# Will this change to a Trainium2 kernel pass its check?

The kernel runs 3 model parts in a row (nomic, lumina, bloom560) on the 8 cores of one Trainium2 chip. It is written with Tile and Bass and kept as a source tree under src/, which a build step joins into one file. The check builds it, runs it in the instruction-level simulator with the race detector on, and compares the outputs with a reference. The source before the change passes.

## The change

~~~diff
--- a/src/bloom/flow.py
+++ b/src/bloom/flow.py
@@ -5,7 +5,7 @@
     for _ in range(n):
         yield
 def layer(core, exchange, parts_came, next_came):
-    yield from pause(16)
+    yield from pause(20)
     yield from b_qkv.gather_x(core, parts_came, next_came[1])
     yield from b_qkv.project(core)
     b_att.bias(core)
--- a/src/common/heads.py
+++ b/src/common/heads.py
@@ -4,4 +4,6 @@
     return (3 * g + 1) // 2, ((3 * g - 1) // 2, 64)
 def columns(odd):
     return odd * 64, 128 - odd * 128
+def xored(value, constant):
+    return ((value + (constant & 2)) & 2) + ((value + (constant & 1)) & 1)
 
--- a/src/lumina/attention.py
+++ b/src/lumina/attention.py
@@ -1,5 +1,4 @@
 from src.common.attention import Attention, constants
-from src.common.heads import head_slots
 from src.lumina.config import BLOCK, T, UNIT
 def surround(core, exchange, after):
     t = core.t
@@ -17,14 +16,14 @@
     t = core.t
     def moves(which, slots):
         def of(r):
-            pair, (tile, row) = head_slots(r)
             out = []
             for s in slots:
                 cols = slice(BLOCK * s, BLOCK * (s + 1))
                 if which == "A":
-                    out.append((r ^ s, t["l_mixT"][:, pair, :], t["l_mixA"][:, cols]))
+                    out.append((r ^ s, t["l_mixT"][:, s if s > 3 else 8 + s, :], t["l_mixA"][:, cols]))
                 else:
-                    out.append((r ^ s, t["l_mixT"][row:row + 64, tile, :], t["l_mixB"][:, cols]))
+                    row = 64 * (r % 2)
+                    out.append((r ^ s, t["l_mixT"][row:row + 64, s // 2, :], t["l_mixB"][:, cols]))
             return out
         return of
     return [exchange.post("l_mix_b", moves("B", range(8)), [scaled[1]]), exchange.post("l_mix_far", moves("A", range(4, 8)), [scaled[3]]),
--- a/src/lumina/ffn.py
+++ b/src/lumina/ffn.py
@@ -57,7 +57,7 @@
     mark = two_halves(core, core.side.next(), NEXT, [t["l_hidb"][:, m, :] for m in range(EARLY)],
                       lambda cols: [units["d", m // 2][:, m % 2, cols] for m in range(EARLY)], t["l_bpart"])
     return exchange.post("l_bparts", lambda r: [(to, t["l_bparts"][NEXT * r:NEXT * (r + 1), :], t["l_bpart"][:, :]) for to in range(8)], [mark])
-PIECES = ((0, 512), (512, 512), (1024, 256), (1280, 256))
+PIECES = ((0, 512), (512, 512), (1024, 384), (1408, 128))
 def _down(core, units, which, cols, ps, between):
     t = core.t
     for m in range(0, FT, 4):
--- a/src/lumina/flow.py
+++ b/src/lumina/flow.py
@@ -37,10 +37,7 @@
     att.run()
     core.banks.unwide(att.wide)
     arrived = l_att.send(core, exchange, att.scaled)
-    core.warm(core.banks.slot[7], 12)
     b_cache.values(core, core.now())
-    for m in arrived:
-        m.left.wait(v)
     x2 = l_out.project(core, arrived)
     marks = l_out.normalize(core, x2)
     came, next_came = l_out.share(core, exchange, marks)
--- a/src/lumina/inputs.py
+++ b/src/lumina/inputs.py
@@ -1,5 +1,5 @@
 from concourse import bass
-from src.common.heads import columns
+from src.common.heads import columns, xored
 from src.lumina.config import KD, MODS
 def vectors(core):
     ins, p = core.ins, core.params
@@ -8,9 +8,8 @@
     for name, low, high in (("l_gain0", "q", "q"), ("l_gain1", "k", "k"), ("l_gain2", "q", "k")):
         p.halves(name, ins[f"lumina_g_{low}n"], ins[f"lumina_g_{high}n"])
 def tables(core):
-    g, h = core.pid >> 1, core.pid
     for s in range(8):
-        block = ((h + s % 2) & 1) * 4 + ((g + 2 * (s // 4)) & 2) + ((g + s // 2 % 2) & 1)
+        block = ((core.pid + s % 2) & 1) * 4 + xored(core.pid >> 1, s // 2)
         for n, name in enumerate(("lumina_cos", "lumina_sin")):
             core.stream.load("l_tables", core.t["l_cs"][:, n, s, :], core.ins[name][bass.ds(block * 128, 128), :])
 def modulation(core):
@@ -24,9 +23,9 @@
     for at, name, first, n in ((0, "q", pair, 128), (128, "k", pair, 128), (256, "q", single, 64), (320, "k", single, 64),
                                (384, "v", pair, 128), (512, "v", single, 64)):
         load("l_wraw", w[:, :, at:at + n], views[name][:, :, bass.ds(first, n)])
-def weights(core, name, source, after, pieces=2):
-    out, view = core.t[name], core.ins[source].rearrange("(k p) c -> p k c", p=128)
-    n = out.shape[1] // pieces
-    for i in range(pieces):
-        core.stream.load(name, out[:, n * i:n * (i + 1), :], view[:, n * i:n * (i + 1), :], after)
+def out_projection(core, after):
+    tiles = [3 * xored(core.pid >> 1, g) + 1 for g in range(4)]
+    tiles += [3 * xored(core.pid >> 1, s // 2) + 2 * ((core.pid + s % 2) & 1) for s in (4, 5, 6, 7, 0, 1, 2, 3)]
+    for k, tile in enumerate(tiles):
+        core.stream.load("l_wo", core.t["l_wo"][:, k, :], core.ins["lumina_w_o"][bass.ds(tile * 128, 128), :], after)
 
--- a/src/lumina/out_proj.py
+++ b/src/lumina/out_proj.py
@@ -6,14 +6,20 @@
 def project(core, arrived):
     t, pe, v = core.t, core.nc.tensor, core.nc.vector
     core.stream.need(pe, "l_wo")
+    quarters = [slice(QUARTER * q, QUARTER * (q + 1)) for q in range(4)]
+    banks = [core.banks.slot[q].take(pe)[:, 0:QUARTER] for q in range(4)]
+    for marks, ks in ((arrived[:1], range(4)), (arrived[1:2], range(4, 8))):
+        for m in marks:
+            m.wait(pe)
+        for ps, cols in zip(banks, quarters):
+            accumulate(core, ps, [(t["l_mixT"][:, k, :], t["l_wo"][:, k, cols]) for k in ks], start=ks[0] == 0, stop=False)
+    arrived[2].wait(pe)
     for m in arrived:
-        m.wait(pe)
+        m.left.wait(v)
     tmp = Ring(Slot(t["l_gated"][:, i, :]) for i in range(2))
-    for q in range(4):
-        cols = slice(QUARTER * q, QUARTER * (q + 1))
+    for q, (ps, cols) in enumerate(zip(banks, quarters)):
         bank = core.banks.slot[q]
-        ps = bank.take(pe)[:, 0:QUARTER]
-        done = core.pe.by(accumulate(core, ps, [(t["l_mixT"][:, k, :], t["l_wo"][:, k, cols]) for k in range(KD)]))
+        done = core.pe.by(accumulate(core, ps, [(t["l_mixT"][:, k, :], t["l_wo"][:, k, cols]) for k in range(8, KD)], start=False))
         done.wait(v)
         slot = tmp.next()
         slot.take(v)
--- a/src/nomic/flow.py
+++ b/src/nomic/flow.py
@@ -100,7 +100,7 @@
     core.kt_ready = [b_cache.turn(core, banks, two) for two in range(8)][-2:]
     core.stream.hold(far)
     core.l_units.load(7, [fed, *lefts])
-    l_in.weights(core, "l_wo", "lumina_w_o", core.kt_ready, 4)
+    l_in.out_projection(core, core.kt_ready)
     core.l_units.load(2, [*core.kt_ready, *lefts])
     return (own, *near), far, y_came
 
--- a/src/nomic/out_proj.py
+++ b/src/nomic/out_proj.py
@@ -7,20 +7,22 @@
 def project(core, arrived):
     t, pe, c = core.t, core.nc.tensor, core.c
     core.stream.need(pe, "n_wo", "n_x_own")
-    for m in arrived:
+    tiles = []
+    for n, (rows, at, name) in enumerate(ROWS):
+        for j in range(2):
+            tiles.append((rows, at, slice(HALF * j, HALF * (j + 1)), name, core.banks.slot[2 * n + j].take(pe)[0:rows, 0:HALF]))
+    def add(ks, **kw):
+        for rows, at, cols, _, ps in tiles:
+            accumulate(core, ps, [(t["n_mixT"][:, k, at:at + rows], t["n_wo"][:, k, cols]) for k in ks], start=False, **kw)
+            yield core.pe.by(core.last_matmul)
+    for rows, at, cols, name, ps in tiles:
+        accumulate(core, ps, [(c["ident"][0:rows, 0:rows], t[f"n_x_{name}"][0:rows, cols])], stop=False)
+    arrived[0].wait(pe)
+    list(add((1, 4), stop=False))
+    for m in arrived[1:]:
         m.wait(pe)
-    out = []
-    for n, (rows, at, name) in enumerate(ROWS):
-        halves = []
-        for j in range(2):
-            cols = slice(HALF * j, HALF * (j + 1))
-            bank = core.banks.slot[2 * n + j]
-            ps = bank.take(pe)[0:rows, 0:HALF]
-            accumulate(core, ps, [(c["ident"][0:rows, 0:rows], t[f"n_x_{name}"][0:rows, cols])], stop=False)
-            accumulate(core, ps, [(t["n_mixT"][:, k, at:at + rows], t["n_wo"][:, k, cols]) for k in range(KD)], start=False)
-            halves.append(ps)
-        out.append((halves, core.pe.by(core.last_matmul)))
-    return out
+    marks = list(add((0, 2, 3, 5)))
+    return [([tiles[2 * n][4], tiles[2 * n + 1][4]], marks[2 * n + 1]) for n in range(2)]
 def normalize(core, tiles):
     t, v, pe = core.t, core.nc.vector, core.nc.tensor
     ready = []
~~~

## Review

The diff reorders the tiles of l_mixT and l_wo and moves the left waits of the l_mix posts into src/lumina/out_proj.py. Where are l_mixT, l_mixA, l_mixB, l_wo, n_mixT and n_wo placed in memory, written and read, and who calls head_slots, weights and PIECES?

~~~text
$ grep -rnE 'l_mix|l_wo\b|"l_wo|n_mixT|n_wo|head_slots|weights\(|PIECES|l_gated' src
src/bloom/cache.py:27:def weights(core, after):
src/schedule.py:10:from src.lumina.ffn import PIECES
src/schedule.py:28:    for q, (_, n) in enumerate(PIECES):
src/schedule.py:45:        for q, (first, n) in enumerate(PIECES):
src/common/glu.py:28:    halves = [(ps[32 * j:32 * j + rows, :], weights(slice(512 * j, 512 * (j + 1)))) for j in range(2)]
src/common/heads.py:1:def head_slots(g):
src/nomic/flow.py:103:    l_in.weights(core, "l_wo", "lumina_w_o", core.kt_ready, 4)
src/nomic/inputs.py:36:    load("n_wo", t["n_wo"][:, :, :], ins["nomic_w_o"].rearrange("(k p) c -> p k c", p=128))
src/nomic/plan.py:10:    w.take("n_wo", [128, KD, D], BF16, (N_PREP, N_OUT))
src/nomic/plan.py:24:    a.take("n_mixT", [128, KD, BLOCK], BF16, (N_ATT, N_OUT))
src/nomic/attention.py:2:from src.common.heads import head_slots
src/nomic/attention.py:22:            pair, (tile, row) = head_slots(g)
src/nomic/attention.py:27:                    out.append((2 * i + h, t["n_mixT"][:, pair, :], t["n_mixA"][:, cols]))
src/nomic/attention.py:29:                    out.append((2 * i + h, t["n_mixT"][row:row + 64, tile, :], t["n_mixB"][:, cols]))
src/nomic/out_proj.py:9:    core.stream.need(pe, "n_wo", "n_x_own")
src/nomic/out_proj.py:20:            accumulate(core, ps, [(t["n_mixT"][:, k, at:at + rows], t["n_wo"][:, k, cols]) for k in range(KD)], start=False)
src/lumina/flow.py:11:from src.lumina.ffn import PIECES
src/lumina/flow.py:52:    b_cache.weights(core, [*core.now(), y_came.left])
src/lumina/flow.py:62:    for q in range(len(PIECES)):
src/lumina/inputs.py:27:def weights(core, name, source, after, pieces=2):
src/lumina/plan.py:14:    Region(core, WO, F2, (L_QKV, L_OUT)).take("l_wo", [128, KD, D], BF16)
src/lumina/plan.py:32:    o.take("l_gated", [128, 2, D // 4], F32)
src/lumina/plan.py:33:    Region(core, o.at, S, (L_FIN, L_FIN)).take("l_gated_y", [128, 512], F32)
src/lumina/plan.py:62:    a.take("l_mixA", [128, T], BF16)
src/lumina/plan.py:63:    a.take("l_mixB", [64, T], BF16)
src/lumina/plan.py:64:    Region(core, F1 + 3072, WO, (L_QKV, L_OUT)).take("l_mixT", [128, KD, BLOCK], BF16)
src/lumina/fold.py:17:            self._weights(m - self.FIRST - 1)
src/lumina/fold.py:18:    def _weights(self, k):
src/lumina/finish.py:3:from src.lumina.ffn import PIECES
src/lumina/finish.py:7:    first, n = PIECES[q]
src/lumina/finish.py:13:    slot = core.l_gated_y
src/lumina/attention.py:2:from src.common.heads import head_slots
src/lumina/attention.py:13:        return t["l_mixA"][64 * h:64 * (h + 1), cols] if h < 2 else t["l_mixB"][:, cols]
src/lumina/attention.py:20:            pair, (tile, row) = head_slots(r)
src/lumina/attention.py:25:                    out.append((r ^ s, t["l_mixT"][:, pair, :], t["l_mixA"][:, cols]))
src/lumina/attention.py:27:                    out.append((r ^ s, t["l_mixT"][row:row + 64, tile, :], t["l_mixB"][:, cols]))
src/lumina/attention.py:30:    return [exchange.post("l_mix_b", moves("B", range(8)), [scaled[1]]), exchange.post("l_mix_far", moves("A", range(4, 8)), [scaled[3]]),
src/lumina/attention.py:31:            exchange.post("l_mix_near", moves("A", range(4)), [scaled[5]])]
src/lumina/ffn.py:36:    core.l_gated_y = Slot(t["l_gated_y"])
src/lumina/ffn.py:60:PIECES = ((0, 512), (512, 512), (1024, 256), (1280, 256))
(44 lines in all)
~~~

The grep placed l_mixT at F1 + 3072 and l_wo at WO in src/lumina/plan.py lines 64 and 14, and l_gated_y at line 33; PIECES is used in src/schedule.py, src/lumina/flow.py and src/lumina/finish.py. What are the extents, addresses and phases of those tiles, and which tiles lie beside them?

~~~text
$ cat -n src/lumina/plan.py | sed -n '1,80p'
1	from src.common.arena import Region
2	from src.common.core import BF16, F32
3	from src.common.layout import END, F1, F2, FFN_STATE, KEYS, P, P_FOLDED, P_MOD, P_TABLES, P_WORK, S, W, WO
4	from src.common.norms import Moments
5	from src.common.stages import L_ATT, L_FFN, L_FIN, L_OUT, L_QKV, N_ATT, N_FFN, N_FIN, N_OUT, N_PREP, N_QKV
6	from src.lumina.config import BLOCK, D, EARLY, FT, HEADS, KD, KX, MODS, NEXT, PAIR, T
7	def place(core, low):
8	    w = Region(core, W, W + 9 * 6144, (L_QKV, L_FFN))
9	    for i in range(9):
10	        w.take(f"l_kept{i}" if i < 2 else f"l_unit{i - 2}", [128, 3072], BF16)
11	    w = Region(core, FFN_STATE + 18432, F2, (L_FFN, L_FFN))
12	    for i in range(7, 10):
13	        w.take(f"l_unit{i}", [128, 3072], BF16)
14	    Region(core, WO, F2, (L_QKV, L_OUT)).take("l_wo", [128, KD, D], BF16)
15	    Region(core, P, P_FOLDED, (N_PREP, N_FFN)).take("l_wraw", [128, KD, 3 * 64 * HEADS], BF16)
16	    Region(core, P_FOLDED, P_MOD, (N_FFN, L_QKV)).take("l_wf", [128, KX, 3 * 64 * HEADS], BF16)
17	    Region(core, P_MOD, P_TABLES, (N_PREP, N_OUT)).take("l_wmod", [128, KD, MODS * 128], BF16)
18	    low.take("l_cs", [128, 2, T // 128, 32], BF16)
19	    e = Region(core, P_TABLES, S, (N_PREP, N_ATT))
20	    e.take("l_nat", [128, T // 128, 256], BF16)
21	    Region(core, P_TABLES, S, (N_FFN, L_OUT)).take("l_m2", [128, D], BF16)
22	    e.life = (N_QKV, L_QKV)
23	    e.take("l_tabT", [128, 2, T], BF16)
24	    low.take("l_m5", [128, D], BF16)
25	    Region(core, P_WORK, S, (N_FFN, N_FFN)).take("l_fold", [128, 2, 3 * 64 * HEADS], F32)
26	    Region(core, P_WORK, S, (N_FIN, N_FIN)).take("l_xn", [128, D // 2], BF16)
27	    Region(core, P_MOD, P_WORK, (N_FIN, L_QKV)).take("l_xnT", [128, 8, KX, BLOCK], BF16)
28	    core.t["l_rope_at"] = Region(core, P_WORK, P_TABLES, (L_QKV, L_QKV))
29	    core.t["l_att_at"] = Region(core, P_WORK, P_WORK + 10400, (L_ATT, L_ATT))
30	    o = Region(core, P_WORK, P_WORK + 10400, (L_OUT, L_OUT))
31	    o.take("l_xn2", [128, D], BF16)
32	    o.take("l_gated", [128, 2, D // 4], F32)
33	    Region(core, o.at, S, (L_FIN, L_FIN)).take("l_gated_y", [128, 512], F32)
34	    o.take("l_h2T_own", [128, KD, BLOCK], BF16, (L_OUT, L_FFN))
35	    e = Region(core, P + 16384, P_WORK, (L_OUT, L_FIN))
36	    e.take("l_h2b", [128, KD, NEXT], BF16)
37	    e.take("l_x2b", [128, 8, NEXT], F32)
38	    e.take("l_bparts", [128, 1024], BF16)
39	    e.take("l_x2b_own", [128, 8, NEXT], F32)
40	    e.take("l_h2b_own", [128, KD, NEXT], BF16)
41	    e.life = (L_FFN, L_FIN)
42	    e.take("l_hidb", [128, EARLY, NEXT], BF16)
43	    e.take("l_bpart", [NEXT, 1024], BF16)
44	    e.take("l_silu", [128, 2, PAIR + NEXT], BF16)
45	    core.t["spare"] = e
46	    s = Region(core, S, END, (N_PREP, L_FIN))
47	    s.take("l_scond", [128, KD], BF16)
48	    s.take("l_modc", [128, MODS], F32)
49	    s.take("l_modT", [128, 8, MODS], F32)
50	    s.take("l_plus", [128, 2, KD], F32)
51	    s.take("l_modb", [128, 8 * MODS], BF16)
52	    s.take("l_bias", [128, 2, 3], F32)
53	    s.take("l_vbias", [1, 64 * HEADS], BF16)
54	    s.take("l_ones", [1, 128], BF16)
55	    core.t["l_mo"] = [Moments(s, f"l_mo{i}", 4) for i in range(2)]
56	    core.t["small"] = s
57	    a = Region(core, F2, P, (L_QKV, L_ATT))
58	    a.take("l_KT", [128, HEADS, T], BF16)
59	    a.take("l_QT", [128, HEADS, T], BF16)
60	    a.take("l_V", [128, T // 128, HEADS, 128], BF16)
61	    a.life = (L_ATT, L_OUT)
62	    a.take("l_mixA", [128, T], BF16)
63	    a.take("l_mixB", [64, T], BF16)
64	    Region(core, F1 + 3072, WO, (L_QKV, L_OUT)).take("l_mixT", [128, KD, BLOCK], BF16)
65	    Region(core, F1 + 6144, WO, (L_QKV, L_ATT)).take("l_QA", [128, T], BF16)
66	    Region(core, W + 9 * 6144, KEYS, (L_QKV, L_ATT)).take("l_KA", [128, T], BF16)
67	    b = Region(core, F2, P, (L_OUT, L_FIN))
68	    b.take("l_x2", [128, D], F32)
69	    b.life = (L_OUT, L_FFN)
70	    b.take("l_h2T", [128, KD, BLOCK], BF16)
71	    b.take("l_H", [128, KD, PAIR + NEXT], BF16)
72	    g = Region(core, FFN_STATE, FFN_STATE + 18432, (L_FFN, L_FIN))
73	    g.take("l_rs", [128, D], BF16)
74	    g.take("l_y", [128, D], BF16)
75	    g.take("l_hidT", [128, FT, PAIR], BF16)
76	    g.take("l_part", [128, D], BF16)
~~~

The earlier grep showed exchange.post called at src/lumina/attention.py lines 30 and 31 with three l_mix posts, whose targets the change reorders. How does post turn the per-rank move lists into transfers, semaphore counts and waits, and what does the left attribute of its result order?

~~~text
$ cat -n src/common/exchange.py | sed -n '1,80p'
1	from concourse import bass
2	from src.common.sems import Mark
3	from src.common.topology import RANKS, address, die, engine_masks, rank_of
4	ROWS = 4
5	def _ones(masks):
6	    return sum(bin(m).count("1") for m in masks)
7	def _start(ap):
8	    return ap.start_partition() if str(ap.space).endswith("SB") or "SBUF" in str(ap.space) else 0
9	def _pieces(dst, src, engine, engines):
10	    at = (_start(dst) or _start(src)) // ROWS
11	    runs = sorted(range(engine, src.shape[0] // ROWS, engines), key=lambda j: ((at + j) >> 4, (at + j) & 7))
12	    first = len(runs) * engine // 16 % len(runs)
13	    return [([src[ROWS * j:ROWS * (j + 1)]], dst[ROWS * j:ROWS * (j + 1)]) for j in runs[first:] + runs[:first]]
14	class Post:
15	    def __init__(self, count, left, moves, after, near_only):
16	        self.count, self.left, self.after, self.near_only = count, left, after, near_only
17	        self.moves = [moves(r) for r in range(RANKS)]
18	        self._spread(16)
19	        if not self._even():
20	            self._spread(min(_ones([m]) for masks in self.masks for m in masks))
21	            assert self._even(), (self.came, self.own)
22	        count.n += max(self.came)
23	        left.n += max(self.own)
24	        self.mark = Mark(count, count.n)
25	        self.mark.left = Mark(left, left.n)
26	    def _spread(self, most):
27	        self.masks = [engine_masks(r, [(m[0], m[2].shape[0] // ROWS) for m in self.moves[r]], most, self.near_only) for r in range(RANKS)]
28	        self.own = [_ones(masks) for masks in self.masks]
29	        self.came = [0] * RANKS
30	        for moves, masks in zip(self.moves, self.masks):
31	            for (to, _, _), mask in zip(moves, masks):
32	                self.came[to] += _ones([mask])
33	    def _even(self):
34	        return len(set(self.came) - {0}) == 1 and len(set(self.own) - {0}) == 1
35	    def emit(self, pool, arm):
36	        r = rank_of(arm)
37	        for m in self.after:
38	            pool.wait_ge(m.count.sem, m.n)
39	        batch = []
40	        for (to, dst, src), mask in sorted(zip(self.moves[r], self.masks[r]), key=lambda m: die(m[0][0]) == die(r)):
41	            pa = address(arm, to)
42	            to_core = dict(rid=pa.rid, pnc=pa.pnc, write_sem=self.count.sem)
43	            if len(self.moves[r]) > 1:
44	                batch.append(bass.RemoteDMATransfer(dma_engine_mask=mask, srcs=[src], dsts=[bass.Dst(dst, **to_core)]))
45	                continue
46	            engines = [e for e in range(16) if mask >> e & 1]
47	            for i, e in enumerate(engines):
48	                pieces = [(s, [bass.Dst(d, **to_core)]) for s, d in _pieces(dst, src, i, len(engines))]
49	                batch.append(bass.RemoteDMATransfer(dma_engine_mask=1 << e, pieces=pieces))
50	        if batch:
51	            pool.remote_dma_fused(batch, local_sem=self.left.sem)
52	        else:
53	            pool.sem_inc(self.left.sem, max(self.own))
54	        if not self.came[r]:
55	            pool.sem_inc(self.count.sem, max(self.came))
56	class Chore:
57	    def __init__(self, count, build, after):
58	        self.count, self.build, self.after = count, build, after
59	        count.n += 1
60	        self.mark = Mark(count, count.n)
61	    def emit(self, pool, arm):
62	        for m in self.after:
63	            pool.wait_ge(m.count.sem, m.n)
64	        self.build(pool).then_inc(self.count.sem, 1)
65	class Exchange:
66	    def __init__(self, core):
67	        self.core, self.items = core, []
68	    def post(self, name, moves, after=(), near_only=False):
69	        p = Post(self.core.count(name), self.core.count(name + "_left"), moves, list(after), near_only)
70	        self.items.append(p)
71	        return p.mark
72	    def chore(self, build, after=()):
73	        c = Chore(self.core.pool, build, list(after))
74	        self.items.append(c)
75	        return c.mark
76	    def emit(self):
77	        pool = self.core.nc.gpsimd
78	        counts = {id(p.left): p.left for p in self.items if isinstance(p, Post)}
79	        for arm in pool.switch_core_id(n=256):
80	            for item in self.items:
~~~

The earlier grep showed l_mixA and l_mixB as the sources of the posts in src/lumina/attention.py. What do all lines of that file say of surround, of the order of scaled marks, of the banks that run uses, and of the wide bank that flow.py releases before project?

~~~text
$ cat -n src/lumina/attention.py | sed -n '1,60p'
1	from src.common.attention import Attention, constants
2	from src.common.heads import head_slots
3	from src.lumina.config import BLOCK, T, UNIT
4	def surround(core, exchange, after):
5	    t = core.t
6	    for view, value in constants(t["l_KT"], t["l_QT"], t["l_V"]):
7	        after = [exchange.chore(lambda pool, view=view, value=value: pool.memset(view, value), after)]
8	    return after[0]
9	def bound(core):
10	    t = core.t
11	    att = Attention(core, t["l_att_at"], t["l_att_at"], T, UNIT, T, rows_on_dve=False)
12	    def dest(h, cols):
13	        return t["l_mixA"][64 * h:64 * (h + 1), cols] if h < 2 else t["l_mixB"][:, cols]
14	    att.bind(t["l_KT"], t["l_QT"], t["l_KA"], t["l_QA"], t["l_V"], dest, core.banks.wide(0, 2), core.banks.ring(4, 5, 6), core.banks.slot[7])
15	    return att
16	def send(core, exchange, scaled):
17	    t = core.t
18	    def moves(which, slots):
19	        def of(r):
20	            pair, (tile, row) = head_slots(r)
21	            out = []
22	            for s in slots:
23	                cols = slice(BLOCK * s, BLOCK * (s + 1))
24	                if which == "A":
25	                    out.append((r ^ s, t["l_mixT"][:, pair, :], t["l_mixA"][:, cols]))
26	                else:
27	                    out.append((r ^ s, t["l_mixT"][row:row + 64, tile, :], t["l_mixB"][:, cols]))
28	            return out
29	        return of
30	    return [exchange.post("l_mix_b", moves("B", range(8)), [scaled[1]]), exchange.post("l_mix_far", moves("A", range(4, 8)), [scaled[3]]),
31	            exchange.post("l_mix_near", moves("A", range(4)), [scaled[5]])]
~~~

The diff removes core.warm, which used core.banks.slot[7], and the left waits from src/lumina/flow.py. What do the lines before and after project in that file do, and which tiles or banks do they touch between send, values, project and share?

~~~text
$ cat -n src/lumina/flow.py | sed -n '1,80p'
1	from src.bloom import attention as b_att
2	from src.bloom import cache as b_cache
3	from src.bloom import flow as bloom
4	from src.common.rope import Rope
5	from src.lumina import attention as l_att
6	from src.lumina import ffn as l_ffn
7	from src.lumina import finish as l_fin
8	from src.lumina import out_proj as l_out
9	from src.lumina import qkv as l_qkv
10	from src.lumina.config import EARLY, FT, UNIT
11	from src.lumina.ffn import PIECES
12	def layer(core, exchange, near, far, y_came):
13	    pe, v = core.nc.tensor, core.nc.vector
14	    for m in near:
15	        m.wait(pe)
16	    rope = Rope(core, core.t["l_rope_at"], UNIT, "pairs", core.banks.ring(0, 1), core.banks.ring(2, 3), core.banks.ring(4, 5))
17	    vring = core.banks.ring(6, 7)
18	    for chunk in range(2):
19	        if chunk:
20	            far.wait(pe)
21	        for i, kind in enumerate(("keys", "queries", "single")):
22	            rope.run(l_qkv.job(core, kind, chunk))
23	            if chunk == 0 or i:
24	                l_qkv.value(core, vring, 3 * chunk + i)
25	    rope.flush()
26	    l_qkv.value(core, vring, 3)
27	    for b in (6, 7):
28	        l_qkv.value(core, vring, b)
29	    core.warm(core.banks.slot[1], 4)
30	    core.dve.mark().wait(pe)
31	    core.l_padded.wait(pe)
32	    far.wait(v)
33	    att = l_att.bound(core)
34	    att.begin((1, 0))
35	    att.open()
36	    core.act.mark().wait(pe)
37	    att.run()
38	    core.banks.unwide(att.wide)
39	    arrived = l_att.send(core, exchange, att.scaled)
40	    core.warm(core.banks.slot[7], 12)
41	    b_cache.values(core, core.now())
42	    for m in arrived:
43	        m.left.wait(v)
44	    x2 = l_out.project(core, arrived)
45	    marks = l_out.normalize(core, x2)
46	    came, next_came = l_out.share(core, exchange, marks)
47	    ready = l_out.join(core, came, next_came)
48	    b_att.prepare(core)
49	    core.stream.hold(came)
50	    core.l_units.load(3, core.now())
51	    b_att.loads(core)
52	    b_cache.weights(core, [*core.now(), y_came.left])
53	    l_ffn.start(core)
54	    core.warm(core.banks.slot[7], 8)
55	    for m in (ready, *marks):
56	        m.wait(pe)
57	    l_ffn.hidden(core, core.l_units, range(EARLY))
58	    parts_came = l_ffn.early(core, exchange, core.dve.mark())
59	    steps = bloom.layer(core, exchange, parts_came, next_came)
60	    between = lambda: next(steps, None)
61	    hid = l_ffn.hidden(core, core.l_units, range(EARLY, FT), between)
62	    for q in range(len(PIECES)):
63	        bank, came = l_ffn.down(core, exchange, core.l_units, q, hid, between)
64	        l_fin.piece(core, exchange, q, bank, came)
65	    for _ in steps:
66	        pass
~~~

plan.py put l_x2 at F2 under l_KT and l_mixA after l_V, and Exchange.post gives each l_mix post its own count and left; attention.py showed posts after scaled[1], scaled[3] and scaled[5]. Flow.py showed unwide before send. The hazards are banks 0 to 3 taken before all arrivals, tile order against l_wo rows, left waits, bank 7 without warm, register arithmetic and PIECES widths. How do the Slot objects behind unwide carry waits?

~~~text
$ cat -n src/common/banks.py | sed -n '1,60p'
1	from concourse import mybir
2	from src.common.sems import Ring, Slot
3	F32, BF16 = mybir.dt.float32, mybir.dt.bfloat16
4	BANK = 512
5	class Banks:
6	    def __init__(self, nc):
7	        self.all = nc.alloc_psum_tensor("psum_all", [128, 8 * BANK], F32)
8	        self.slot = [Slot(self.all[:, BANK * b:BANK * (b + 1)]) for b in range(8)]
9	    def ring(self, *numbers):
10	        return Ring([self.slot[b] for b in numbers])
11	    def wide(self, *firsts):
12	        ring = Ring([Slot(self.pair(b)) for b in firsts])
13	        for slot, b in zip(ring.slots, firsts):
14	            slot.give(*self.slot[b].owed, *self.slot[b + 1].owed)
15	        return ring
16	    def unwide(self, ring):
17	        for slot, b in zip(ring.slots, (0, 2)):
18	            self.slot[b].give(*slot.owed)
19	            self.slot[b + 1].give(*slot.owed)
20	    def pair(self, b):
21	        return self.all[:, BANK * b:BANK * (b + 2)].rearrange("p (b c) -> p b c", b=2)
22	def half_words(view):
23	    return view.bitcast(BF16)
~~~

banks.py showed that unwide gives both banks under each wide slot the owed marks of that slot, so banks 0 to 3 carry marks into project. Still open are the identity of core.pid and the posts' rank, and the semantics of take, give, by, need and accumulate. Which lines define and use those?

~~~text
$ grep -rnE 'pid\b|def rank_of|xored|def (accumulate|by|take|give|load|need|hold|warm|wait|mark)\b|owed|last_matmul =|return \(3 \*|QUARTER =|KD, |^ROWS|arm\.' src
src/bloom/norm.py:18:    wide = lambda row: mom[:, row:row + 1, :].to_broadcast([128, KD, B])
src/bloom/norm.py:19:    column = lambda name: core.params.col(name, 0, KD).unsqueeze(2).to_broadcast([128, KD, B])
src/bloom/plan.py:5:from src.bloom.config import B, D, FT, KD, PAST
src/bloom/plan.py:10:    Region(core, P_WORK, P_WORK + 6144, (L_FFN, END)).take("b_wqkv", [128, KD, 384], BF16)
src/bloom/plan.py:12:    a.take("b_wu", [128, KD, 128 * FT], BF16)
src/bloom/plan.py:18:    c.take("b_wo", [128, KD, 128], BF16)
src/bloom/plan.py:24:    r.take("b_mixes", [128, KD, B], BF16)
src/bloom/plan.py:25:    r.take("b_ys", [128, KD, B], F32)
src/bloom/plan.py:26:    s.take("b_xT", [128, KD, B], BF16)
src/bloom/plan.py:27:    s.take("b_x", [128, KD, B], F32)
src/bloom/plan.py:28:    s.take("b_c", [128, KD, B], F32)
src/bloom/plan.py:29:    s.take("b_sq", [128, KD, B], F32)
src/bloom/plan.py:30:    s.take("b_h", [128, KD, B], BF16)
src/bloom/qkv.py:15:    gate = t["l_modT"][:, :, :].rearrange("p r m -> p (r m)")[:, 60:60 + KD].unsqueeze(2).to_broadcast([128, KD, B])
src/schedule.py:38:        core.pid, core.front_pid = nc.sync.partition_id(), nc.scalar.partition_id()
src/common/mm.py:1:def accumulate(core, out, pairs, start=True, stop=True, **kw):
src/common/mm.py:5:    core.last_matmul = inst
src/common/arena.py:21:    def take(self, name, shape, dtype, life=None):
src/common/core.py:31:    def warm(self, bank, n, columns=512):
src/common/banks.py:14:            slot.give(*self.slot[b].owed, *self.slot[b + 1].owed)
src/common/banks.py:18:            self.slot[b].give(*slot.owed)
src/common/banks.py:19:            self.slot[b + 1].give(*slot.owed)
src/common/stream.py:6:    def load(self, name, out, in_, after=()):
src/common/stream.py:15:    def hold(self, *marks):
src/common/stream.py:18:    def need(self, eng, *names):
src/common/consts.py:32:def load(core, region, epsilons, tables):
src/common/exchange.py:4:ROWS = 4
src/common/sems.py:4:    def wait(self, eng):
src/common/sems.py:9:    def by(self, inst, step=1):
src/common/sems.py:13:    def mark(self):
src/common/sems.py:15:    def wait(self, eng, n):
src/common/sems.py:22:        self.view, self.owed = view, []
src/common/sems.py:23:    def take(self, *engs):
src/common/sems.py:24:        for mark in self.owed:
src/common/sems.py:28:    def give(self, *marks):
src/common/sems.py:29:        self.owed = list(marks)
src/common/heads.py:4:    return (3 * g + 1) // 2, ((3 * g - 1) // 2, 64)
src/common/topology.py:16:def rank_of(arm):
src/common/topology.py:17:    return arm.logical % RANKS
src/common/topology.py:19:    logical = arm.logical - rank_of(arm) + rank
(87 lines in all)
~~~

The grep showed give replacing owed at src/common/sems.py line 29, and core.pid as a sync-engine partition id at src/schedule.py line 38. PIECES is also read at lines 28 and 45 of that file. What do those lines size from PIECES, and does the file tie the stream that loads l_wo to the sync engine of core.pid?

~~~text
$ cat -n src/schedule.py | sed -n '1,80p'
1	from concourse import mybir
2	from src.bloom import plan as b_plan
3	from src.common.arena import Region
4	from src.common.core import BF16, F32, Core
5	from src.common.exchange import Exchange
6	from src.common.layout import LOW, W
7	from src.common.stages import END, N_PREP
8	from src.lumina import flow as lumina
9	from src.lumina import plan as l_plan
10	from src.lumina.ffn import PIECES
11	from src.nomic import flow as nomic
12	from src.nomic import plan as n_plan
13	from src.nomic.config import D, T
14	def finished(core, done):
15	    act, fin = core.nc.scalar, core.count("fin")
16	    for m in (core.pe.mark(), core.dve.mark(), core.pool.mark(), *(c.mark() for name, c in core.counts.items() if name.endswith("_left"))):
17	        m.wait(act)
18	    fin.by(act.activation(core.t["done"][:, :], core.c["eps1e-05"][0:1, :], mybir.ActivationFunctionType.Copy))
19	    stored = {"b_out": core.dve.mark(), **{name: core.counts[name].mark() for name in core.dram}}
20	    for name, mark in stored.items():
21	        tensor = core.dram[name] if name in core.dram else core.t[name]
22	        done.setdefault((mark.count.sem, mark.n), []).append(tensor[:, :])
23	    done[fin.sem, fin.n] = [t[:] for t in core.arena.tensors if t is not core.t["b_out"]] + [core.banks.all[:, :]]
24	def run(tc, ins, outs):
25	    core = Core(tc, ins)
26	    nc = tc.nc
27	    core.dram["n_y0"] = nc.dram_tensor("n_y0", [T, D], BF16)
28	    for q, (_, n) in enumerate(PIECES):
29	        core.dram[f"l_y1{q}"] = nc.dram_tensor(f"l_y1{q}", [1024, n], BF16)
30	    region = Region(core, LOW, W, (N_PREP, END))
31	    core.t["done"] = region.take("done", [1, 1], F32)
32	    region.take("zeros", [128, 512], BF16)
33	    n_plan.place(core)
34	    l_plan.place(core, region)
35	    b_plan.place(core)
36	    exchange, done = Exchange(core), {}
37	    with tc.tile_critical(name="layers", done=done):
38	        core.pid, core.front_pid = nc.sync.partition_id(), nc.scalar.partition_id()
39	        nomic.begin(core, region)
40	        lumina.layer(core, exchange, *nomic.layer(core, exchange))
41	        exchange.emit()
42	        finished(core, done)
43	    with tc.If(nc.partition_id() == 0):
44	        nc.sync.dma_start(out=outs[0][:, :], in_=core.dram["n_y0"][:, :])
45	        for q, (first, n) in enumerate(PIECES):
46	            nc.sync.dma_start(out=outs[1][:, first:first + n], in_=core.dram[f"l_y1{q}"][:, :])
47	        nc.sync.dma_start(out=outs[2][:, :], in_=core.t["b_out"][:, :])
~~~

schedule.py sizes one DRAM tensor per piece from PIECES at lines 28 to 29, copies them out at lines 45 to 46 and takes core.pid on sync at line 38; these lines do not name the stream's engine. The diff has PE wait on nomic's arrived[0] and multiply tiles 1 and 4 ahead of tiles 0, 2, 3 and 5. Which post stands first in nomic's arrived, and which lines of src/nomic take banks or load n_x tiles?

~~~text
$ grep -rnE 'post\(|arrived|banks\.|bank\.|n_x_|need\(|ROWS =|ident|moves\(|near|far\b|normalize|halves, |stream\.|pid|\.give' src/nomic
src/nomic/flow.py:24:    core.stream.hold(after)
src/nomic/flow.py:36:    core.warm(core.banks.slot[4], 8)
src/nomic/flow.py:37:    core.ident_ready.wait(pe)
src/nomic/flow.py:38:    turn = core.banks.ring(6, 7)
src/nomic/flow.py:46:    rope = Rope(core, core.t["n_rope_at"], UNIT, "halves", core.banks.ring(0, 1), core.banks.ring(2, 3))
src/nomic/flow.py:47:    core.stream.need(pe, "w_kA", "w_qA", "w_B")
src/nomic/flow.py:49:    vring = core.banks.ring(4, 5)
src/nomic/flow.py:67:    core.banks.unwide(att.wide)
src/nomic/flow.py:68:    arrived = n_att.send(core, exchange, att.scaled)
src/nomic/flow.py:69:    core.warm(core.banks.slot[7], 6)
src/nomic/flow.py:70:    core.params.turn(core.banks.slot[4])
src/nomic/flow.py:74:    l_prep.turn(core, core.banks.ring(5, 6), core.dve.mark())
src/nomic/flow.py:75:    tiles = n_out.project(core, arrived)
src/nomic/flow.py:77:    marks = n_out.normalize(core, tiles)
src/nomic/flow.py:89:    y_main = n_fin.normalize(core, 0, MAIN, "main", *main)
src/nomic/flow.py:90:    own = l_hand.turn(core, core.banks.slot[4], l_hand.normalize(core, y_main))
src/nomic/flow.py:91:    near, far = l_hand.share(core, exchange, own)
src/nomic/flow.py:93:    y_rest = n_fin.normalize(core, 1, REST, "rest", *rest)
src/nomic/flow.py:94:    lefts = [main_came.left, rest_came.left, *(m.left for m in arrived)]
src/nomic/flow.py:96:    y_came = n_fin.gather(core, exchange, [y_main, y_rest, far])
src/nomic/flow.py:99:    banks = core.banks.ring(0, 1, 2, 3)
src/nomic/flow.py:101:    core.stream.hold(far)
src/nomic/flow.py:105:    return (own, *near), far, y_came
src/nomic/inputs.py:5:    t, load, pid = core.t, core.stream.load, core.pid
src/nomic/inputs.py:6:    sides = (pid & 1, (pid + 1) & 1)
src/nomic/inputs.py:10:            load(f"x{5 * side + i}", t["n_x_nat"][:, 5 * side + i:5 * side + i + 2, 0:D], mains[:, i:i + 2, :])
src/nomic/inputs.py:11:        load(f"x{5 * side + 4}", t["n_x_nat"][:, 5 * side + 4, 0:D], _side(core.ins["nomic_x"][0:256, :], h, 1)[0])
src/nomic/inputs.py:13:            _projections(core, pid, ("w_kA", "w_qA"))
src/nomic/inputs.py:14:    _projections(core, pid, ("w_B", "w_v"))
src/nomic/inputs.py:18:    t, load, pid = core.t, core.front.load, core.front_pid
src/nomic/inputs.py:19:    for side, h in enumerate((pid & 1, (pid + 1) & 1)):
src/nomic/inputs.py:24:def _projections(core, pid, names):
src/nomic/inputs.py:26:    pair, single = columns((pid >> 1) & 1)
src/nomic/inputs.py:31:            core.stream.load(name, w[:, :, at:at + n], views[source][:, :, bass.ds(first, n)])
src/nomic/inputs.py:33:    ins, t, load, block = core.ins, core.t, core.stream.load, (core.pid & 1) * 4 + ((core.pid >> 1) & 3)
src/nomic/inputs.py:34:    load("n_x_own", t["n_x_main"][:, :], ins["nomic_x"][bass.ds(256 + block * MAIN, MAIN), :])
src/nomic/inputs.py:35:    load("n_x_own", t["n_x_rest"][:, :], ins["nomic_x"][bass.ds(block * REST, REST), :])
src/nomic/inputs.py:44:        core.stream.load(f"n_w{name[0]}", out[:, n * i:n * (i + 1), :], view[:, n * i:n * (i + 1), :], after)
src/nomic/plan.py:21:    a.take("n_x_main", [128, D], BF16, (N_PREP, N_OUT))
src/nomic/plan.py:22:    a.take("n_x_rest", [REST, D], BF16, (N_PREP, N_OUT))
(92 lines in all)
~~~

The lines show that project in src/nomic/flow.py line 75 follows unwide and send, and that n_x_main and n_x_rest load under the one key n_x_own; they do not show the first post of arrived. In which order do nomic's mix posts stand, and where do bloom's steps after pause post, against lumina's posts per piece?

~~~text
$ grep -rnE 'exchange\.post\(|yield from|pause\(|between\(|which == |moves\("' src
src/bloom/norm.py:20:    yield from _average(core, x, mom[:, 0, :])
src/bloom/norm.py:23:    yield from _average(core, sq, mom[:, 1, :])
src/bloom/flow.py:4:def pause(n):
src/bloom/flow.py:8:    yield from pause(16)
src/bloom/flow.py:9:    yield from b_qkv.gather_x(core, parts_came, next_came[1])
src/bloom/flow.py:10:    yield from b_qkv.project(core)
src/bloom/flow.py:12:    yield from b_att.scores(core)
src/bloom/flow.py:13:    yield from pause(4)
src/bloom/flow.py:14:    yield from b_att.mix(core)
src/bloom/flow.py:16:    yield from pause(10)
src/bloom/flow.py:18:    yield from pause(13)
src/bloom/flow.py:19:    yield from b_out.ffn(core, came)
src/bloom/flow.py:22:    yield from pause(12)
src/bloom/attention.py:98:    return exchange.post("b_mix", lambda r: [(to, t["b_mixes"][:, r, :], t["b_mix"][:, :]) for to in range(8)], [core.mix_ready])
src/bloom/qkv.py:23:    yield from norm(core, t["b_x"], "b_g_a", "b_b_a")
src/bloom/out.py:15:    return exchange.post("b_y", lambda r: [(to, t["b_ys"][:, r, :], t["b_y"][:, :]) for to in range(8)], [mark])
src/bloom/out.py:21:    yield from norm(core, x, "b_g_m", "b_b_m")
src/bloom/out.py:41:    return exchange.post("b_parts", lambda r: [(to, t["b_parts"][B * r:B * (r + 1), :], t["b_part"][:, :]) for to in range(8)], [mark])
src/common/glu.py:11:        between()
src/common/glu.py:13:        between()
src/nomic/finish.py:25:    return exchange.post("n_y0", moves, marks)
src/nomic/attention.py:26:                if which == "A":
src/nomic/attention.py:32:    return [exchange.post("n_mix_b", moves("B", range(4)), [scaled[1]]), exchange.post("n_mix_a0", moves("A", range(2)), [scaled[3]]),
src/nomic/attention.py:33:            exchange.post("n_mix_a1", moves("A", range(2, 4)), [scaled[5]])]
src/nomic/ffn.py:22:        between(m)
src/nomic/ffn.py:40:    main = exchange.post("n_rs_main", lambda r: [(r ^ 1, t["n_rs_main"][:, :], t["n_part_main"][:, :])], marks)
src/nomic/ffn.py:45:    rest = exchange.post("n_rs_rest", lambda r: [(r ^ 1, t["n_rs_rest"][:, :], t["n_part_rest"][REST:2 * REST, :])], marks)
src/nomic/out_proj.py:64:    return exchange.post("n_x1T", lambda r: [(r ^ 1, t["n_x1T"][:, 1, :, :], t["n_x1T"][:, 0, :, :])], marks)
src/lumina/handover.py:26:    first = exchange.post("l_xnT_pair", moves((1, 2)), [ready])
src/lumina/handover.py:27:    near = exchange.post("l_xnT_near", moves((3,)), [ready])
src/lumina/handover.py:28:    far = exchange.post("l_xnT_far", moves((4, 5, 6, 7)), [first.left])
src/lumina/mod.py:20:    return exchange.post("l_mod", moves, [mark])
src/lumina/fold.py:10:    def between(self, m):
src/lumina/finish.py:24:    exchange.post(f"l_y1{q}", moves, [mark])
src/lumina/attention.py:24:                if which == "A":
src/lumina/attention.py:30:    return [exchange.post("l_mix_b", moves("B", range(8)), [scaled[1]]), exchange.post("l_mix_far", moves("A", range(4, 8)), [scaled[3]]),
src/lumina/attention.py:31:            exchange.post("l_mix_near", moves("A", range(4)), [scaled[5]])]
src/lumina/ffn.py:59:    return exchange.post("l_bparts", lambda r: [(to, t["l_bparts"][NEXT * r:NEXT * (r + 1), :], t["l_bpart"][:, :]) for to in range(8)], [mark])
src/lumina/ffn.py:66:        inst = accumulate(core, ps, pairs, start=m == 0, stop=m + 4 == FT and which == slice(BLOCK, PAIR))
src/lumina/ffn.py:68:            between()
(46 lines in all)
~~~

The lines put n_mix_b first in nomic's list at src/nomic/attention.py line 32, as add((1, 4)) needs. Bloom's steps hold posts b_mix, b_y and b_parts, and lumina posts l_y1q per piece from src/lumina/finish.py line 24. How does the code from line 58 of src/lumina/ffn.py use the piece widths, the banks, the partial sums and the between calls that drive the shifted pause?

~~~text
$ cat -n src/lumina/ffn.py | sed -n '27,100p'
27	        del self.order[:count]
28	    def lhsT(self, name, m):
29	        if m % 2 == 0:
30	            self.core.stream.need(self.core.nc.tensor, f"l_{name}{m // 2}")
31	        return [self.view[name, m // 2][:, k, 128 * (m % 2):128 * (m % 2 + 1)] for k in range(KD)]
32	def start(core):
33	    t = core.t
34	    core.glu_banks = core.banks.ring(4, 5, 6, 7)
35	    core.l_silu = Ring(Slot(t["l_silu"][:, i, :]) for i in range(2))
36	    core.l_gated_y = Slot(t["l_gated_y"])
37	    core.l_down, core.side = core.banks.ring(0, 1), core.banks.ring(2, 3)
38	def hidden(core, units, tiles, between=lambda: None):
39	    t = core.t
40	    for m in tiles:
41	        early = m < EARLY
42	        width = PAIR + NEXT if early else PAIR
43	        dests = [(t["l_hidT"][:, m, :], lambda view: view[:, 0:PAIR])]
44	        if early:
45	            dests.append((t["l_hidb"][:, m, :], lambda view: view[:, PAIR:PAIR + NEXT]))
46	        mark = tile(core, units.lhsT("g", m), units.lhsT("u", m), [t["l_H"][:, k, 0:width] for k in range(KD)], width, core.l_silu, dests, between)
47	        if m % 2:
48	            for name in "gu":
49	                units.slot[name, m // 2].give(core.pe.mark())
50	            units.load(2)
51	    return mark
52	def early(core, exchange, ready):
53	    t, pe = core.t, core.nc.tensor
54	    ready.wait(pe)
55	    core.stream.need(pe, "l_d0", "l_d1")
56	    units = core.l_units.view
57	    mark = two_halves(core, core.side.next(), NEXT, [t["l_hidb"][:, m, :] for m in range(EARLY)],
58	                      lambda cols: [units["d", m // 2][:, m % 2, cols] for m in range(EARLY)], t["l_bpart"])
59	    return exchange.post("l_bparts", lambda r: [(to, t["l_bparts"][NEXT * r:NEXT * (r + 1), :], t["l_bpart"][:, :]) for to in range(8)], [mark])
60	PIECES = ((0, 512), (512, 512), (1024, 256), (1280, 256))
61	def _down(core, units, which, cols, ps, between):
62	    t = core.t
63	    for m in range(0, FT, 4):
64	        core.stream.need(core.nc.tensor, f"l_d{m // 2}", f"l_d{m // 2 + 1}")
65	        pairs = [(t["l_hidT"][:, i, which], units.view["d", i // 2][:, i % 2, cols]) for i in range(m, m + 4)]
66	        inst = accumulate(core, ps, pairs, start=m == 0, stop=m + 4 == FT and which == slice(BLOCK, PAIR))
67	        if m + 4 < FT:
68	            between()
69	    return core.pe.by(inst)
70	def down(core, exchange, units, q, ready, between):
71	    t, pe = core.t, core.nc.tensor
72	    first, n = PIECES[q]
73	    cols = slice(first, first + n)
74	    ready.wait(pe)
75	    bank = core.l_down.next()
76	    ps = bank.take(pe)[:, 0:n]
77	    mark = copy_out(core, True, t["l_part"][:, cols], ps, _down(core, units, slice(BLOCK, PAIR), cols, ps, between))
78	    bank.give(mark)
79	    came = exchange.post(f"l_rs{q}", lambda r: [(r ^ 1, t["l_rs"][:, cols], t["l_part"][:, cols])], [mark])
80	    between()
81	    bank = core.l_down.next()
82	    _down(core, units, slice(0, BLOCK), cols, bank.take(pe)[:, 0:n], between)
83	    between()
84	    return bank, came
~~~

ffn.py lines 72 to 84 slice everything by n, take banks 0 and 1 only, and call between equally often whatever the width; the side ring holds banks 2 and 3. Still open: both projects now write banks 0 to 3 before own attention's last post arrives. From unwide's owed, which reader marks does Attention give its wide slots?

~~~text
$ grep -rnE 'wide|\.give\(|\.take\(|\.wait\(|def |scaled|\.by\(|next\(\)' src/common/attention.py
10:def constants(KT, QT, V):
13:    def __init__(self, core, region, sums_region, queries, unit, keys, rows_on_dve):
20:        self.part = region.take("att_part", [128, qt, 2 * self.parts, 3], F32)
21:        self.top = region.take("att_top", [128, qt, 3], F32)
22:        self.split = region.take("att_split", [128, qt, 2], BF16)
23:        self.scaled, self.moved = [], core.pe.mark()
24:        self.probs = Ring(Slot(region.take(f"att_p{i}", [128, unit], BF16)) for i in range(7))
25:        self.sums = Slot(sums_region.take("att_sums", [64, unit], F32))
26:    def bind(self, KT, QT, KA, QA, V, dest, wide, narrow, product):
28:        self.wide, self.narrow, self.product = wide, narrow, product
29:    def _tiles(self, j):
31:    def _pair(self, q, p):
35:    def _single(self, q, p):
38:    def _maxima(self, operands, out, axes):
40:        slot = self.wide.next()
41:        pair = slot.take(core.nc.tensor)
44:        core.pe.by(inst).wait(v)
45:        slot.give(core.dve.by(v.tensor_reduce(out, pair[:, :, 0:self.width], getattr(mybir.AxisListType, axes), mybir.AluOpType.max)))
46:    def _split(self, u):
50:        core.dve.mark().wait(v)
51:        self.moved.wait(v)
55:            core.dve.by(v.tensor_reduce(top, self.part[:, span, 0:parts, h], mybir.AxisListType.X, mybir.AluOpType.max)).wait(v)
56:        core.dve.by(v.tensor_copy(self.split[:, span, 0], top)).wait(v)
57:        self.ready = core.dve.by(v.tensor_sub(self.split[:, span, 1], top, self.split[:, span, 0]))
58:    def _move(self, u):
61:        slot = self.wide.next()
62:        pair = slot.take(pe)
63:        self.ready.wait(pe)
68:        done = self.moved = core.pe.by(inst)
71:            done.wait(v)
72:            mark = core.dve.by(v.tensor_copy(out, in_))
75:        slot.give(mark)
77:    def _plan(self, order, extra):
86:    def begin(self, order, extra=()):
91:    def open(self):
95:    def run(self):
105:            self.rows_ready.wait(self.core.nc.tensor)
127:    def _scores(self, u, kt, exps):
130:        slot = self.narrow.next()
131:        ps = slot.take(core.nc.tensor)[:, 0:self.unit]
(57 lines in all)
~~~

The lines showed wide slots given back with a DVE mark at src/common/attention.py line 45 and with a mark at line 75, and unwide hands what a slot owes to banks 0 to 3; the early takes therefore keep their waits. Hazards of tile order, left waits and piece widths come out clean on the lines read. Still open are register arithmetic for l_wo, values without warm, and bloom's later start. Does the changed kernel pass the check?

## Verdict

1. Lumina now multiplies mix tiles as each post arrives, with l_mixT and l_wo reordered. From r = d xor s, B fills tile s//2 at row 64*(r%2), matching w_o tile 3*g+1 in l_wo 0 to 3; far A fills tiles 4 to 7, near A tiles 8 to 11, matching 3*g plus 2 for odd ranks. The posts' order in attention.py lines 30 to 31 fits the waits.
2. Banks 0 to 3 were taken after all arrivals. Attention gives wide slots marks (lines 45 and 75), and unwide (banks.py lines 16 to 19) passes them on, so take still waits.
3. l_x2 at F2 (plan.py lines 57 to 68) reuses attention's region. DVE still waits on all three left marks before the quarter loop, and inside the loop on PE, which has by then waited for all arrivals.
4. Nomic posts n_mix_b first (attention.py line 32), likely tiles 1 and 4; n_x tiles share the key n_x_own, still needed first.
5. PIECES keeps four pieces of at most 512 columns; ffn.py lines 72 to 84 and schedule.py lines 28 to 46 follow n.
6. Open: the sync registers of twelve dynamic l_wo loads (likely fine, as l_tables loads similarly), values without warm on bank 7, finish.py, and bloom's steps after pause(20), whose waits likely follow their producers. The heaviest risk, tile order, comes out right.

Forecast: passes.

## The check

~~~text
tile_stack_nomic_lumina_bloom560.py: 50 modules, 2194 lines
Relative error of output 0 in the simulator: 4.426e-03
Relative error of output 1 in the simulator: 5.023e-03
Relative error of output 2 in the simulator: 6.404e-03
1 passed
~~~

## What the pass rests on

The check passed with relative errors 4.426e-03, 5.023e-03 and 6.404e-03, so the items left open did not fail. The result does not show which wait it rests on; the diff points to the wait of PE on arrived[2] before tiles 8 to 11. Does the changed project hold any other PE wait between the far arrival and those reads?

~~~text
$ cat -n src/lumina/out_proj.py | sed -n '1,42p'
1	from src.common.banks import half_words
2	from src.common.mm import accumulate, transposes
3	from src.common.norms import rstd
4	from src.common.sems import Ring, Slot
5	from src.lumina.config import BLOCK, D, EPS, KD, NEXT, QUARTER
6	def project(core, arrived):
7	    t, pe, v = core.t, core.nc.tensor, core.nc.vector
8	    core.stream.need(pe, "l_wo")
9	    quarters = [slice(QUARTER * q, QUARTER * (q + 1)) for q in range(4)]
10	    banks = [core.banks.slot[q].take(pe)[:, 0:QUARTER] for q in range(4)]
11	    for marks, ks in ((arrived[:1], range(4)), (arrived[1:2], range(4, 8))):
12	        for m in marks:
13	            m.wait(pe)
14	        for ps, cols in zip(banks, quarters):
15	            accumulate(core, ps, [(t["l_mixT"][:, k, :], t["l_wo"][:, k, cols]) for k in ks], start=ks[0] == 0, stop=False)
16	    arrived[2].wait(pe)
17	    for m in arrived:
18	        m.left.wait(v)
19	    tmp = Ring(Slot(t["l_gated"][:, i, :]) for i in range(2))
20	    for q, (ps, cols) in enumerate(zip(banks, quarters)):
21	        bank = core.banks.slot[q]
22	        done = core.pe.by(accumulate(core, ps, [(t["l_mixT"][:, k, :], t["l_wo"][:, k, cols]) for k in range(8, KD)], start=False))
23	        done.wait(v)
24	        slot = tmp.next()
25	        slot.take(v)
26	        gated = core.dve.by(v.tensor_mul(slot.view, ps, t["l_m2"][:, cols]))
27	        bank.give(gated)
28	        gated.wait(v)
29	        at = QUARTER * q % (D // 2)
30	        mark = core.dve.by(v.tensor_add(t["l_x2"][:, cols], slot.view, t["n_y_main"][:, at:at + QUARTER]))
31	        slot.give(mark)
32	        mark.wait(v)
33	        core.dve.by(v.bn_stats(t["l_mo"][1].raw[:, q, :], t["l_x2"][:, cols]))
34	    return core.dve.mark()
35	def normalize(core, ready):
36	    t, pe, v = core.t, core.nc.tensor, core.nc.vector
37	    mo = t["l_mo"][1]
38	    ready.wait(v)
39	    agg = core.dve.by(v.bn_aggr(mo.mv[:, :], mo.raw[:, :, :]))
40	    inv = rstd(core, mo, 128, EPS, [agg])
41	    inv.wait(v)
42	    agg.wait(v)
~~~

The diff's arrived[2] wait guards tiles 8 to 11 of l_mixT, a tensor that starts at F1 + 3072 for stages L_QKV to L_OUT. Which earlier regions lie from F1 on, so that a read before the near post lands would meet their bytes or unwritten ones?

~~~text
$ grep -rnE '\bF1\b' src
src/bloom/plan.py:3:from src.common.layout import F1, F2, KEYS, P, P_WORK, S, WO
src/bloom/plan.py:7:    Region(core, KEYS, F1, (L_QKV, B_ATT)).take("b_KT", [128, B, PAST], BF16)
src/bloom/plan.py:16:    Region(core, F1, WO, (L_FFN, END)).take("b_wd", [128, FT, D], BF16)
src/common/layout.py:1:LOW, W, A, F1, WO, F2, P, S, END = 16512, 26624, 70400, 101248, 109568, 146432, 169728, 226304, 229368
src/common/layout.py:7:KEYS = F1 - 16384
src/nomic/plan.py:3:from src.common.layout import A, F1, F2, P, W, WO
src/nomic/plan.py:19:    a = Region(core, A, F1, (N_PREP, N_FIN))
src/nomic/plan.py:32:    e = Region(core, F1, F2 + 1024, (N_PREP, N_QKV))
src/nomic/plan.py:44:    f = Region(core, F1, WO, (N_FIN, L_OUT))
src/lumina/plan.py:3:from src.common.layout import END, F1, F2, FFN_STATE, KEYS, P, P_FOLDED, P_MOD, P_TABLES, P_WORK, S, W, WO
src/lumina/plan.py:64:    Region(core, F1 + 3072, WO, (L_QKV, L_OUT)).take("l_mixT", [128, KD, BLOCK], BF16)
src/lumina/plan.py:65:    Region(core, F1 + 6144, WO, (L_QKV, L_ATT)).take("l_QA", [128, T], BF16)
~~~

The lines show no other PE wait between line 13, on the far post, and the reads of tiles 8 to 11 at line 22; src/nomic/plan.py line 32 places an earlier region from F1 over the same addresses, its tiles not printed. This patch removes line 16 alone. Does the check then stop at a read of l_mixT, at the race detector, or not at all?

Line 16 of src/lumina/out_proj.py makes PE wait for the post l_mix_near, which brings tiles 8 to 11 of l_mixT from cores r xor s, s 0 to 3. Line 13 waits for l_mix_b and l_mix_far alone, on other counts. Without line 16 the matmuls of line 22 can start while those remote writes are still on their way, so the matmul likely reads bytes of an earlier tensor or unwritten ones, and the check of reads should stop it before the race detector compares the accesses.

~~~diff
--- a/src/lumina/out_proj.py
+++ b/src/lumina/out_proj.py
@@ -13,7 +13,6 @@
             m.wait(pe)
         for ps, cols in zip(banks, quarters):
             accumulate(core, ps, [(t["l_mixT"][:, k, :], t["l_wo"][:, k, cols]) for k in ks], start=ks[0] == 0, stop=False)
-    arrived[2].wait(pe)
     for m in arrived:
         m.left.wait(v)
     tmp = Ring(Slot(t["l_gated"][:, i, :]) for i in range(2))
~~~

Likely a bad read: the matmul at line 22 of src/lumina/out_proj.py should meet l_mixT bytes in tiles 8 to 11 that are uninitialized or conflict with an earlier tensor; a data race if near data has already landed.

~~~text
tile_stack_nomic_lumina_bloom560.py: 50 modules, 2193 lines
E   concourse.bass_interp.WorkerRaceCondition: Worker process crashed during simulation: 1 (exit code 1), 3 (exit code 1), 7 (exit code 1), 8 (exit code 1)
E   Worker 1 raised bass_rust.RaceCondition: Multi-core race on timed_kernel/l_mixT_192: prior op issued by core 0, current op issued by core 0 (detected on core 0)
E   READ(timed_kernel/l_mixT_192) without proper synchronization with prior op WRITE(timed_kernel/l_mixT_192) that updates l_mix_near to 4, but this READ only waited on l_mix_near >= 0.
E   Prior Instruction I-5086 :  PL RemoteDMAHostgenTriggerAnt wait:S[dve]>=295 out=[dt.bfloat16@timed_kernel/l_mixT_192_set+1024:[[1536, 128], [1, 128]], dt.bfloat16@timed_kernel/l_mixT_192_set+1152:[[1536, 128], [1, 128]], dt.bfloat16@timed_kernel/l_mixT_192_set+1280:[[1536, 128], [1, 128]], dt.bfloat16@timed_kernel/l_mixT_192_set+1408:[[1536, 128], [1, 128]]] in=[dt.bfloat16@timed_kernel/l_mixA_190_set:[[1024, 128], [1, 128]], dt.bfloat16@timed_kernel/l_mixA_190_set+128:[[1024, 128], [1, 128]], dt.bfloat16@timed_kernel/l_mixA_190_set+256:[[1024, 128], [1, 128]], dt.bfloat16@timed_kernel/l_mixA_190_set+384:[[1024, 128], [1, 128]]] local_sem_update=SyncUpdate(sync_type='semaphore', id=156, ant_name='l_mix_near_left', update_mode='sem-add-imm', update_value=16, update_reg=None) dma_engine_masks=[15, 3840, 240, 61440] alu_ops=[0, 0, 0, 0] n_srcs=[1, 1, 1, 1] n_dsts=[1, 1, 1, 1] dst_core_ids=[4, 5, 6, 7] dst_routing_ids=[0, 0, 0, 0] dst_write_sems=[155, 155, 155, 155] dst_write_sem_names=['l_mix_near', 'l_mix_near', 'l_mix_near', 'l_mix_near'] src_core_ids=[256, 256, 256, 256] src_read_
E   Current Instruction I-3337 :  PE Matmult out=[dt.float32@psum_all_set:[[4096, 128], [1, 384]]] in=[dt.bfloat16@timed_kernel/l_wo_149_set+12288:[[18432, 128], [1, 384]], dt.bfloat16@timed_kernel/l_mixT_192_set+1024:[[1536, 128], [1, 128]]] start_tensor_calc=False stop_tensor_calc=False tile_size=(128, 128) tile_position=(0, 0)  layer=timed_kernel
E   Prior WRITE AP: PhysicalAccessPattern(ap=[[1536, 128], [1, 128]], offset=1024, dtype=dt.bfloat16, dynamic_ap_info=None, memref='timed_kernel/l_mixT_192', memsetref='timed_kernel/l_mixT_192_set', shape_register=None, bass_ap=None)
E   Current READ AP: PhysicalAccessPattern(ap=[[1536, 128], [1, 128]], offset=1024, dtype=dt.bfloat16, dynamic_ap_info=None, memref='timed_kernel/l_mixT_192', memsetref='timed_kernel/l_mixT_192_set', shape_register=None, bass_ap=None)
E   Shadow view of prior WRITE:224
E   Shadow view of current READ:224
E   Prior Instruction Traceback:
E     File "test_sim_stack_nomic_lumina_bloom560.py", line 1161, in test_tile_stack_nomic_lumina_bloom560
E       _rtest()
E     File "test_sim_stack_nomic_lumina_bloom560.py", line 867, in test_tile_stack_nomic_lumina_bloom560
E       _ret = tile_stack_nomic_lumina_bloom560_kernel(tc, ins, outs)
E     File "src/main.py:8, in tile_stack_nomic_lumina_bloom560_kernel
E       schedule__run(tc, ins, outs)
E     File "src/schedule.py:41, in schedule__run
E       exchange.emit()
E     File "src/common/exchange.py:81, in emit
E       item.emit(pool, arm)
E     File "src/common/exchange.py:51, in emit
E       pool.remote_dma_fused(batch, local_sem=self.left.sem)
E     File "concourse/bass.py", line 778, in checked
E   Current Instruction Traceback:
E     File "test_sim_stack_nomic_lumina_bloom560.py", line 1161, in test_tile_stack_nomic_lumina_bloom560
E       _rtest()
E     File "test_sim_stack_nomic_lumina_bloom560.py", line 867, in test_tile_stack_nomic_lumina_bloom560
E       _ret = tile_stack_nomic_lumina_bloom560_kernel(tc, ins, outs)
E     File "src/main.py:8, in tile_stack_nomic_lumina_bloom560_kernel
E       schedule__run(tc, ins, outs)
E     File "src/schedule.py:40, in schedule__run
E       lumina_flow__layer(core, exchange, *nomic_flow__layer(core, exchange))
E     File "src/lumina/flow.py:41, in lumina_flow__layer
E       x2 = lumina_out_proj__project(core, arrived)
E     File "src/lumina/out_proj.py:21, in lumina_out_proj__project
E       done = core.pe.by(common_mm__accumulate(core, ps, [(t["l_mixT"][:, k, :], t["l_wo"][:, k, cols]) for k in range(8, lumina_config__KD)], start=False))
E     File "src/common/mm.py:4, in common_mm__accumulate
E       inst = core.nc.tensor.matmul(out, lhsT=lhsT, rhs=rhs, start=start and i == 0, stop=stop and i == last, **kw)
E   caused by RuntimeError: in instruction I-3337: OpDebugInfo(OpDebugInfoData { op_name: None, tensorizer_id: None, filename: Some("tile_stack_nomic_lumina_bloom560.py"), lineno: Some(323), bass_funcname: Some("common_mm__accumulate"), kernel_name: Some("test_tile_stack_nomic_lumina_bloom560:timed_kernel"), 
E   (The other workers' errors are in this exception's `raised`, and on stderr.)
1 failed
~~~

## Why

In src/lumina/out_proj.py the changed project multiplies l_mixT tiles 0 to 3 after PE waits for l_mix_b, tiles 4 to 7 after l_mix_far, and tiles 8 to 11 after l_mix_near (line 16). With line 16 removed, worker 1 raised RaceCondition: core 0's matmul read tile 8 having waited only for l_mix_near >= 0, while the prior write updates it to 4. The runs do not isolate the l_wo order, the bank takes, the left waits, PIECES, pause(20) or the nomic change.

A bad read of earlier or unwritten bytes was expected first; the race detector stopped the matmul, with the l_mix_near write as prior op.

In these versions, l_mixT reads held where PE had first waited for each post filling the tiles read, and failed where the l_mix_near wait was missing.

Read before the verdict: src/lumina/plan.py:1-80, src/common/exchange.py:1-80, src/lumina/attention.py:1-60, src/lumina/flow.py:1-80, src/common/banks.py:1-60, src/schedule.py:1-80, src/lumina/ffn.py:27-100.
